# Will this change to a Trainium2 kernel pass its check?

The kernel runs 3 model parts in a row (beit, dsv2, gptneo) on the 8 cores of one Trainium2 chip. It is written with Tile and Bass and kept as a source tree under src/, which a build step joins into one file. The check builds it, runs it in the instruction-level simulator with the race detector on, and compares the outputs with a reference. The source before the change passes.

## The change

~~~diff
--- a/src/beit/attention.py
+++ b/src/beit/attention.py
@@ -1,37 +1,89 @@
 import concourse.bass as bass
 from concourse import mybir
+from src.beit import config
 from src.common.consts import first_column
-from src.beit import config
 ALU = mybir.AluOpType
 ACT = mybir.ActivationFunctionType
 AX = mybir.AxisListType
+TURNED = (3, 7)
+ON_ACT = (0, 2, 4, 6)
 def load(nc, t, ins):
     bias = ins["beit_pos_bias"]
     for h in range(2):
         row = bias[h:h + 1, 0:config.HANKEL]
         windows = bass.AP(tensor=row.tensor, offset=row.offset, ap=[[1, 128], [1, config.HANKEL]])
         nc.scalar.dma_start(t.hank[:, h, :], windows)
-def run(nc, arena, c, t):
+def scores(nc, arena, c, t, s, n):
+    h, i = n // 4, n % 4
+    own, q = slice(h * 64, h * 64 + 64), slice(i * 128, (i + 1) * 128)
+    lo = 384 - 128 * i
+    nc.tensor.matmul(arena.bank(n % 3), c.flip[:], t.hank[:, h, lo:lo + 512], start=True, stop=False)
+    nc.tensor.matmul(arena.bank(n % 3), t.qT[own, q], t.kT[own, :], start=False, stop=True).then_inc(s.pe, 1)
+def mix(nc, arena, t, s, h):
+    own = slice(h * 64, h * 64 + 64)
+    for r in range(4):
+        mm = nc.tensor.matmul(arena.banks[4 + h][own, :], t.v[:, r, own], t.pt[:, h, r, :], start=r == 0, stop=r == 3)
+    mm.then_inc(s.pe, 1)
+def run(nc, arena, c, t, s, at):
+    pe, act, dve, pool = at
     bv = first_column("beit_b_v")
-    for h in range(2):
+    nc.tensor.wait_ge(s.dve, dve)
+    nc.tensor.wait_ge(s.act, act)
+    scores(nc, arena, c, t, s, 0)
+    scores(nc, arena, c, t, s, 1)
+    of_scores = {0: pe + 1, 1: pe + 2}
+    pe += 2
+    evac = {}
+    for n in range(8):
+        h, i = n // 4, n % 4
+        sb, pn, m = arena.bank(n % 3), t.p[:, n % 3, :], t.small[:, 8 + 4 * n:12 + 4 * n]
+        nc.vector.wait_ge(s.pe, of_scores[n])
+        nc.vector.tensor_reduce(m[:, 0:1], sb, AX.X, ALU.max, negate=True).then_inc(s.dve, 1)
+        nc.scalar.wait_ge(s.dve, dve + 1)
+        nc.scalar.activation(pn, sb, ACT.Exp, bias=m[:, 0:1], scale=1.0, accum_out=m[:, 1:2]).then_inc(s.act, 1)
+        nc.vector.wait_ge(s.act, act + 1)
+        nc.vector.reciprocal(m[:, 2:3], m[:, 1:2]).then_inc(s.dve, 1)
+        nc.vector.wait_ge(s.dve, dve + 2)
+        nc.vector.tensor_scalar(pn, pn, m[:, 2:3], None, ALU.mult).then_inc(s.dve, 1)
+        dve, act = dve + 3, act + 1
+        nc.tensor.wait_ge(s.dve, dve)
+        if n >= 2:
+            nc.tensor.wait_ge(*evac[n - 2])
+        tp = arena.bank16(TURNED[n % 2])
+        for r in range(4):
+            turn = nc.tensor.transpose(tp[:, r * 128:(r + 1) * 128], pn[:, r * 128:(r + 1) * 128], c.eye[:])
+        turn.then_inc(s.pe, 1)
+        pe += 1
+        of_turn = pe
+        if n + 2 < 8:
+            scores(nc, arena, c, t, s, n + 2)
+            pe += 1
+            of_scores[n + 2] = pe
+        if n == 5:
+            nc.tensor.wait_ge(*evac[3])
+            nc.tensor.wait_ge(*evac[2])
+            mix(nc, arena, t, s, 0)
+            pe += 1
+            of_mix = pe
+        dst, src = t.pt[:, h, :, i * 128:(i + 1) * 128], tp[:, 0:512].rearrange("p (r t) -> p r t", r=4)
+        if n in ON_ACT:
+            nc.scalar.wait_ge(s.pe, of_turn)
+            nc.scalar.copy(dst, src).then_inc(s.act, 1)
+            act += 1
+            evac[n] = (s.act, act)
+        else:
+            nc.vector.wait_ge(s.pe, of_turn)
+            nc.vector.tensor_copy(dst, src).then_inc(s.dve, 1)
+            dve += 1
+            evac[n] = (s.dve, dve)
+    nc.tensor.wait_ge(*evac[6])
+    nc.tensor.wait_ge(*evac[7])
+    mix(nc, arena, t, s, 1)
+    pe += 1
+    for h, ready in ((0, of_mix), (1, pe)):
         own = slice(h * 64, h * 64 + 64)
-        for i in range(4):
-            n = h * 4 + i
-            s, pn = arena.bank(n % 2), t.p[:, n % 3, :]
-            m = t.small[:, 8 + 4 * n:12 + 4 * n]
-            lo = 384 - 128 * i
-            nc.tensor.matmul(s, c.flip[:], t.hank[:, h, lo:lo + 512], start=True, stop=False)
-            nc.tensor.matmul(s, t.qT[own, i * 128:(i + 1) * 128], t.kT[own, :], start=False, stop=True)
-            nc.vector.tensor_reduce(m[:, 0:1], s, AX.X, ALU.max, negate=True)
-            nc.scalar.activation(pn, s, ACT.Exp, bias=m[:, 0:1], scale=1.0, accum_out=m[:, 1:2])
-            nc.vector.reciprocal(m[:, 2:3], m[:, 1:2])
-            nc.vector.tensor_scalar(pn, pn, m[:, 2:3], None, ALU.mult)
-            tp = arena.bank16(2 + n % 2)
-            for r in range(4):
-                nc.tensor.transpose(tp[:, r * 128:(r + 1) * 128], pn[:, r * 128:(r + 1) * 128], c.eye[:])
-            nc.vector.tensor_copy(t.pt[:, h, :, i * 128:(i + 1) * 128], tp[:, 0:512].rearrange("p (r t) -> p r t", r=4))
-        for r in range(4):
-            nc.tensor.matmul(arena.banks[4][own, :], t.v[:, r, own], t.pt[:, h, r, :], start=r == 0, stop=r == 3)
-        nc.scalar.activation(t.mixT[own, :], arena.banks[4][own, :], ACT.Identity,
-                             bias=c.cols_a[own, bv:bv + 1], scale=1.0)
+        nc.scalar.wait_ge(s.pe, ready)
+        nc.scalar.activation(t.mixT[own, :], arena.banks[4 + h][own, :], ACT.Identity,
+                             bias=c.cols_a[own, bv:bv + 1], scale=1.0).then_inc(s.act, 1)
+    return pe, act + 2, dve, pool
 
--- /dev/null
+++ b/src/beit/loads.py
@@ -0,0 +1,11 @@
+X, WQ, WK, WV, WO, WUP, WDN = 0, 4, 5, 6, 7, 8, 9
+END = 10
+def tiles(ap):
+    return ap.rearrange("(k p) n -> p k n", p=128)
+def loads(t, ins):
+    x = [(t.x[:, i, :], ins["beit_x"][i * 128:(i + 1) * 128, :]) for i in range(4)]
+    w = (("wq", "w_q"), ("wk", "w_k"), ("wv", "w_v"), ("wo", "w_o"), ("wup", "w_up"), ("wdn", "w_down"))
+    return x + [(getattr(t, a)[:], tiles(ins["beit_" + b][:, :])) for a, b in w]
+def tensors(t):
+    return [t.x, t.wq, t.wk, t.wv, t.wo, t.wup, t.wdn]
+
--- a/src/beit/mlp.py
+++ b/src/beit/mlp.py
@@ -1,9 +1,6 @@
 from concourse import mybir
 from src.common.consts import first_column
 ACT = mybir.ActivationFunctionType
-def load(nc, t, ins):
-    nc.sync.dma_start(t.wup[:], ins["beit_w_up"][:, :].rearrange("(k p) n -> p k n", p=128))
-    nc.sync.dma_start(t.wdn[:], ins["beit_w_down"][:, :].rearrange("(k p) n -> p k n", p=128))
 def up(nc, arena, c, t):
     b = first_column("beit_b_up")
     for m in range(4):
--- a/src/beit/norm_in.py
+++ b/src/beit/norm_in.py
@@ -1,27 +1,40 @@
 from concourse import mybir
+from src.beit.loads import X
 from src.common.consts import first_column
-from src.common.norms import inv_sqrt, row_stats
+from src.common.sems import RING
 ALU = mybir.AluOpType
 ACT = mybir.ActivationFunctionType
-def load(nc, t, ins):
-    for i in range(4):
-        nc.sync.dma_start(t.x[:, i, :], ins["beit_x"][i * 128:(i + 1) * 128, :])
-def run(nc, arena, c, t):
+ON_ACT = (2, 3, 6, 7)
+def run(nc, arena, c, t, s):
     g, b = first_column("beit_g_a"), first_column("beit_b_a")
     for i in range(4):
-        row_stats(nc, t.stats[:, i, :, :], t.aggr[:, i, :], t.x[:, i, :])
-        inv_sqrt(nc, t.small[:, i:i + 1], t.aggr[:, i, 1:2], c.eps6[:])
-        nc.vector.tensor_scalar(t.h[:, i, :], t.x[:, i, :], t.aggr[:, i, 0:1], t.small[:, i:i + 1],
-                                ALU.subtract, ALU.mult)
+        nc.vector.wait_ge(s.ring[(X + i) % RING], 16 * ((X + i) // RING + 1))
+        nc.vector.bn_stats(t.stats[:, i, 0, :], t.x[:, i, 0:512])
+        nc.vector.bn_stats(t.stats[:, i, 1, :], t.x[:, i, 512:1024]).then_inc(s.dve, 1)
+        nc.vector.wait_ge(s.dve, 2 * i + 1)
+        nc.vector.bn_aggr(t.aggr[:, i, :], t.stats[:, i, :, :]).then_inc(s.dve, 1)
+        nc.scalar.wait_ge(s.dve, 2 * i + 2)
+        nc.scalar.activation(t.small[:, i:i + 1], t.aggr[:, i, 1:2], ACT.Ln, bias=c.eps6[:]).then_inc(s.act, 1)
+        nc.scalar.wait_ge(s.act, 2 * i + 1)
+        nc.scalar.activation(t.small[:, i:i + 1], t.small[:, i:i + 1], ACT.Exp, scale=-0.5).then_inc(s.act, 1)
+        centre, sem = (nc.vector, s.dve) if i == 3 else (nc.gpsimd, s.pool)
+        centre.wait_ge(s.act, 2 * i + 2)
+        centre.tensor_scalar(t.h[:, i, :], t.x[:, i, :], t.aggr[:, i, 0:1], t.small[:, i:i + 1],
+                             ALU.subtract, ALU.mult).then_inc(sem, 1)
+        nc.tensor.wait_ge(sem, 9 if i == 3 else i + 1)
         for k in range(8):
             out = arena.bank16(k // 2)[:, (k % 2) * 512 + i * 128:(k % 2) * 512 + (i + 1) * 128]
-            nc.tensor.transpose(out, t.h[:, i, k * 128:(k + 1) * 128], c.eye[:])
+            turn = nc.tensor.transpose(out, t.h[:, i, k * 128:(k + 1) * 128], c.eye[:])
+            if i == 3 and k % 2:
+                turn.then_inc(s.pe, 1)
     for k in range(8):
         src = arena.bank16(k // 2)[:, (k % 2) * 512:(k % 2 + 1) * 512]
-        if k % 2:
-            nc.scalar.activation(t.hT[:, k, :], src, ACT.Identity, bias=c.cols_a[:, b + k:b + k + 1],
-                                 scale=c.cols_a[:, g + k:g + k + 1])
+        gain, bias = c.cols_a[:, g + k:g + k + 1], c.cols_a[:, b + k:b + k + 1]
+        if k in ON_ACT:
+            nc.scalar.wait_ge(s.pe, 1 + k // 2)
+            nc.scalar.activation(t.hT[:, k, :], src, ACT.Identity, bias=bias, scale=gain).then_inc(s.act, 1)
         else:
-            nc.vector.tensor_scalar(t.hT[:, k, :], src, c.cols_a[:, g + k:g + k + 1], c.cols_a[:, b + k:b + k + 1],
-                                    ALU.mult, ALU.add)
+            nc.vector.wait_ge(s.pe, 1 + k // 2)
+            nc.vector.tensor_scalar(t.hT[:, k, :], src, gain, bias, ALU.mult, ALU.add).then_inc(s.dve, 1)
+    return 4, 12, 13, 3
 
--- a/src/beit/out_proj.py
+++ b/src/beit/out_proj.py
@@ -5,7 +5,6 @@
 ALU = mybir.AluOpType
 ACT = mybir.ActivationFunctionType
 def load(nc, t, ins, pid):
-    nc.sync.dma_start(t.wo[:], ins["beit_w_o"][:, :].rearrange("(k p) n -> p k n", p=128))
     nc.scalar.dma_start(t.bob[:], ins["beit_b_o"][:].partition_broadcast(64))
     nc.scalar.dma_start(t.xown[:], ins["beit_x"][bass.ds(pid * 64, 64), :])
 def residual(nc, t, ins):
--- a/src/beit/qkv.py
+++ b/src/beit/qkv.py
@@ -1,21 +1,38 @@
 from concourse import mybir
 from src.beit import config
+from src.beit.loads import WK, WQ, WV
+from src.beit.norm_in import ON_ACT
 from src.common.consts import first_column
+from src.common.sems import RING
 ALU = mybir.AluOpType
 ACT = mybir.ActivationFunctionType
-def load(nc, t, ins):
-    for name, w in (("beit_w_q", t.wq), ("beit_w_k", t.wk), ("beit_w_v", t.wv)):
-        nc.sync.dma_start(w[:], ins[name][:, :].rearrange("(k p) n -> p k n", p=128))
-def run(nc, arena, c, t):
+def values(nc, arena, t, r):
+    for k in range(8):
+        mm = nc.tensor.matmul(arena.bank(6)[:, r * 128:(r + 1) * 128], t.hT[:, k, r * 128:(r + 1) * 128], t.wv[:, k, :],
+                              start=k == 0, stop=k == 7)
+    return mm
+def run(nc, arena, c, t, s, at):
+    pe, act, dve, pool = at
     bq, bk = first_column("beit_b_q"), first_column("beit_b_k")
-    for bank, w in ((4, t.wq), (5, t.wk)):
-        for k in range(8):
-            nc.tensor.matmul(arena.bank(bank), w[:, k, :], t.hT[:, k, :], start=k == 0, stop=k == 7)
+    for n in (WQ, WK):
+        nc.tensor.wait_ge(s.ring[n % RING], 16 * (n // RING + 1))
+    for k in range(8):
+        on_act = sum(j in ON_ACT for j in range(k + 1))
+        nc.tensor.wait_ge(s.act, act - 4 + on_act)
+        nc.tensor.wait_ge(s.dve, dve - 4 + k + 1 - on_act)
+        for bank, w in ((4, t.wq), (5, t.wk)):
+            mm = nc.tensor.matmul(arena.bank(bank), w[:, k, :], t.hT[:, k, :], start=k == 0, stop=k == 7)
+            if k == 7:
+                mm.then_inc(s.pe, 1)
+    nc.vector.wait_ge(s.pe, pe + 1)
+    nc.vector.tensor_scalar(t.qT[:], arena.bank(4), c.cols_a[:, bq:bq + 1], config.SCALE, ALU.add, ALU.mult).then_inc(s.dve, 1)
+    nc.scalar.wait_ge(s.pe, pe + 2)
+    nc.scalar.activation(t.kT[:], arena.bank(5), ACT.Identity, bias=c.cols_a[:, bk:bk + 1], scale=1.0).then_inc(s.act, 1)
+    nc.tensor.wait_ge(s.ring[WV % RING], 16 * (WV // RING + 1))
     for r in range(4):
-        for k in range(8):
-            nc.tensor.matmul(arena.bank(6)[:, r * 128:(r + 1) * 128], t.hT[:, k, r * 128:(r + 1) * 128], t.wv[:, k, :],
-                             start=k == 0, stop=k == 7)
-    nc.vector.tensor_scalar(t.qT[:], arena.bank(4), c.cols_a[:, bq:bq + 1], config.SCALE, ALU.add, ALU.mult)
-    nc.scalar.activation(t.kT[:], arena.bank(5), ACT.Identity, bias=c.cols_a[:, bk:bk + 1], scale=1.0)
-    nc.vector.tensor_copy(t.v[:, :, :], arena.bank(6).rearrange("p (r e) -> p r e", r=4))
+        mm = values(nc, arena, t, r)
+    mm.then_inc(s.pe, 1)
+    nc.scalar.wait_ge(s.pe, pe + 3)
+    nc.scalar.copy(t.v[:, :, :], arena.bank(6).rearrange("p (r e) -> p r e", r=4)).then_inc(s.act, 1)
+    return pe + 3, act + 2, dve + 1, pool
 
--- /dev/null
+++ b/src/common/sems.py
@@ -0,0 +1,10 @@
+RING = 24
+class Sems:
+    def __init__(self, tc):
+        self.pe, self.act, self.dve, self.pool, self.sp = (tc.alloc_semaphore(n) for n in ("pe", "act", "dve", "pool", "sp"))
+        self.ring = [tc.alloc_semaphore(f"ring{i}") for i in range(RING)]
+def settle(done, s, at, tensors):
+    for sem, value in zip((s.pe, s.act, s.dve, s.pool), at):
+        if value:
+            done.setdefault((sem, value), []).extend(x[:] for x in tensors)
+
--- /dev/null
+++ b/src/common/stream.py
@@ -0,0 +1,8 @@
+from src.common.sems import RING
+def issue(nc, s, loads, first, last):
+    for n in range(first, last):
+        dst, src = loads[n]
+        if n >= RING:
+            nc.sync.wait_ge(s.ring[n % RING], 16 * (n // RING))
+        nc.sync.dma_start(dst, src).then_inc(s.ring[n % RING], 16)
+
--- a/src/schedule.py
+++ b/src/schedule.py
@@ -7,7 +7,8 @@
 from src.beit import out_proj as b_out
 from src.beit import plan as b_plan
 from src.beit import qkv as b_qkv
-from src.common import consts
+from src.beit import loads as b_loads
+from src.common import consts, stream
 from src.dsv2 import attention as d_attention
 from src.dsv2 import config as d_config
 from src.dsv2 import experts as d_experts
@@ -27,13 +28,15 @@
 from src.gptneo import weights as g_weights
 from src.common.arena import BF16, Arena, Names
 from src.common.exchange import exchange
+from src.common.sems import Sems, settle
 def run(tc, ins, outs):
     nc = tc.nc
     arena = Arena(nc)
     c = Names(arena, consts.TABLE)
     pid = nc.partition_id()
     consts.build(nc, c)
-    t = beit(tc, nc, arena, c, ins, outs, pid)
+    s = Sems(tc)
+    t = beit(tc, nc, arena, c, s, ins, outs, pid)
     d = dsv2(tc, nc, arena, c, ins, outs, pid, t)
     gptneo(tc, nc, arena, c, ins, outs, d)
 def gptneo(tc, nc, arena, c, ins, outs, d):
@@ -79,18 +82,24 @@
     exchange(tc, rows[:, :].rearrange("(a p) c -> p a c", p=128), d.y1n[:], repeat="R p a c -> S p a (R c)")
     nc.sync.dma_start(outs[1][:, :], rows[:, :])
     return d
-def beit(tc, nc, arena, c, ins, outs, pid):
+def beit(tc, nc, arena, c, s, ins, outs, pid):
     t = Names(arena, b_plan.TABLE)
-    b_norm.load(nc, t, ins)
+    nc.scalar.preload_act_table_set("natural_log_exp_and_others")
+    loads = b_loads.loads(t, ins)
+    with tc.tile_critical(name="beit_loads", done={(s.sp, 1): [x[:] for x in b_loads.tensors(t)]}):
+        stream.issue(nc, s, loads, 0, b_loads.END)
+        nc.sync.nop().then_inc(s.sp, 1)
     consts.load_columns(nc, arena, c, ins, "a", 7)
-    b_qkv.load(nc, t, ins)
     b_attention.load(nc, t, ins)
     b_out.load(nc, t, ins, pid)
-    b_mlp.load(nc, t, ins)
-    b_norm.run(nc, arena, c, t)
-    b_qkv.run(nc, arena, c, t)
+    done = {}
+    with tc.tile_critical(name="beit_in", done=done):
+        at = b_norm.run(nc, arena, c, t, s)
+        at = b_qkv.run(nc, arena, c, t, s, at)
+        at = b_attention.run(nc, arena, c, t, s, at)
+        settle(done, s, at, [t.x, t.h, t.hT, t.stats, t.aggr, t.small, t.wq, t.wk, t.wv, t.qT, t.kT, t.v, t.p, t.pt, t.mixT, t.hank,
+                             c.eye, c.flip, c.cols_a, c.eps6, *arena.banks])
     b_out.residual(nc, t, ins)
-    b_attention.run(nc, arena, c, t)
     exchange(tc, t.mixr[:], t.mixT[:], rearrange="R p (S c) -> S p R c")
     b_out.run(nc, arena, c, t)
     exchange(tc, t.hall[:].rearrange("p r k c -> p r (k c)"), t.hs[:].rearrange("p k c -> p (k c)"), repeat="R p c -> S p R c")
~~~

## Review

The change replaces automatic ordering in norm_in, qkv and attention with hand-written semaphores inside tile_critical, and the diff builds t from b_plan.TABLE. Which offsets and byte lengths does src/beit/plan.py give t.p, t.pt, t.h, t.hT, t.wo and the rest, and which tiles share bytes?

~~~text
$ cat -n src/beit/plan.py | sed -n '1,60p'
1	from src.common.arena import BF16, F32
2	TABLE = {
3	    "beit.wq": ("early", 0, [128, 8, 128], BF16),
4	    "beit.wk": ("early", 2048, [128, 8, 128], BF16),
5	    "beit.wv": ("early", 4096, [128, 8, 128], BF16),
6	    "beit.wo": ("early", 6144, [128, 8, 1024], BF16),
7	    "beit.wup": ("early", 22528, [128, 8, 512], BF16),
8	    "beit.wdn": ("early", 30720, [128, 4, 1024], BF16),
9	    "beit.hank": ("early", 38912, [128, 2, 896], BF16),
10	    "beit.x": ("down", 0, [128, 4, 1024], BF16),
11	    "beit.h": ("down", 8192, [128, 4, 1024], BF16),
12	    "beit.hT": ("down", 16384, [128, 8, 512], BF16),
13	    "beit.qT": ("down", 24576, [128, 512], BF16),
14	    "beit.kT": ("down", 25600, [128, 512], BF16),
15	    "beit.v": ("down", 26624, [128, 4, 128], BF16),
16	    "beit.mixT": ("down", 27648, [128, 512], BF16),
17	    "beit.pt": ("down", 8192, [128, 2, 4, 512], BF16),
18	    "beit.p": ("act", 0, [128, 3, 512], BF16),
19	    "beit.x1": ("down", 16384, [64, 1024], F32),
20	    "beit.hn": ("down", 20480, [64, 1024], BF16),
21	    "beit.lsa": ("down", 22528, [64, 1024], BF16),
22	    "beit.bob": ("act", 0, [64, 1024], BF16),
23	    "beit.xown": ("act", 8192, [64, 1024], BF16),
24	    "beit.xres": ("act", 3072, [64, 1024], F32),
25	    "beit.mixr": ("act", 7168, [128, 8, 64], BF16),
26	    "beit.hs": ("act", 8192, [128, 8, 64], BF16),
27	    "beit.x1bT": ("act", 9216, [128, 8, 64], F32),
28	    "beit.hall": ("down", 0, [128, 8, 8, 64], BF16),
29	    "beit.ysrc": ("down", 8192, [128, 8, 8, 64], BF16),
30	    "beit.yall": ("down", 16384, [128, 8, 8, 64], BF16),
31	    "beit.hid": ("down", 24576, [128, 4, 512], BF16),
32	    "beit.y0T": ("act", 11264, [128, 2, 8, 64], BF16),
33	    "beit.h0T": ("act", 8192, [128, 8, 64], BF16),
34	    "beit.y0": ("act", 0, [64, 1024], BF16),
35	    "beit.sq": ("act", 2048, [128, 512], BF16),
36	    "beit.rinv": ("act", 13312, [128, 64], F32),
37	    "beit.stats": ("act", 13568, [128, 4, 2, 6], F32),
38	    "beit.aggr": ("act", 13760, [128, 4, 2], F32),
39	    "beit.small": ("act", 13824, [128, 64], F32),
40	    "beit.bls": ("act", 14080, [128, 8], F32),
41	}
~~~

The table gives t.p act bytes 0 to 3072 and t.bob act bytes 0 to 2048; t.pt and t.h both begin at down 8192. The out_proj.py hunk keeps the bob and xown loads ahead of beit_in, while the schedule hunk puts b_out.residual behind attention. Does residual read t.bob, and what does it write?

~~~text
$ cat -n src/beit/out_proj.py | sed -n '1,50p'
1	import concourse.bass as bass
2	from concourse import mybir
3	from src.common.consts import first_column
4	from src.common.norms import inv_sqrt, row_stats
5	ALU = mybir.AluOpType
6	ACT = mybir.ActivationFunctionType
7	def load(nc, t, ins, pid):
8	    nc.sync.dma_start(t.wo[:], ins["beit_w_o"][:, :].rearrange("(k p) n -> p k n", p=128))
9	    nc.scalar.dma_start(t.bob[:], ins["beit_b_o"][:].partition_broadcast(64))
10	    nc.scalar.dma_start(t.xown[:], ins["beit_x"][bass.ds(pid * 64, 64), :])
11	def residual(nc, t, ins):
12	    nc.scalar.dma_start(t.lsa[:], ins["beit_ls_a"][:].partition_broadcast(64))
13	    nc.gpsimd.tensor_tensor(t.xres[:], t.bob[:], t.lsa[:], ALU.mult)
14	    nc.gpsimd.tensor_tensor(t.xres[:], t.xres[:], t.xown[:], ALU.add)
15	def run(nc, arena, c, t):
16	    g, b = first_column("beit_g_m"), first_column("beit_b_m")
17	    bd, ls = first_column("beit_b_down"), first_column("beit_ls_m")
18	    for n in range(2):
19	        out = arena.bank(5 + n, rows=64)
20	        for k in range(8):
21	            nc.tensor.matmul(out, t.mixr[:, k, :], t.wo[:, k, n * 512:(n + 1) * 512], start=k == 0, stop=k == 7)
22	        cols = slice(n * 512, (n + 1) * 512)
23	        nc.vector.tensor_tensor(t.x1[:, cols], out, t.lsa[:, cols], ALU.mult)
24	        nc.vector.tensor_tensor(t.x1[:, cols], t.x1[:, cols], t.xres[:, cols], ALU.add)
25	    row_stats(nc, t.stats[0:64, 0, :, :], t.aggr[0:64, 0, :], t.x1[:])
26	    inv_sqrt(nc, t.small[0:64, 0:1], t.aggr[0:64, 0, 1:2], c.eps6[0:64, :])
27	    nc.vector.tensor_scalar(t.hn[:], t.x1[:], t.aggr[0:64, 0, 0:1], t.small[0:64, 0:1], ALU.subtract, ALU.mult)
28	    tp = arena.bank16(7)
29	    for k in range(8):
30	        nc.tensor.transpose(tp[:, k * 64:(k + 1) * 64], t.hn[:, k * 128:(k + 1) * 128], c.eye[0:64, 0:64])
31	    for k in range(8):
32	        nc.vector.tensor_scalar(t.hs[:, k, :], tp[:, k * 64:(k + 1) * 64], c.cols_a[:, g + k:g + k + 1],
33	                                c.cols_a[:, b + k:b + k + 1], ALU.mult, ALU.add)
34	    nc.vector.tensor_tensor(t.bls[:], c.cols_a[:, bd:bd + 8], c.cols_a[:, ls:ls + 8], ALU.mult)
35	    xt = arena.bank(0)
36	    for k in range(8):
37	        nc.tensor.transpose(xt[:, k * 64:(k + 1) * 64], t.x1[:, k * 128:(k + 1) * 128], c.eye32[0:64, 0:64])
38	    for k in range(8):
39	        nc.scalar.activation(t.x1bT[:, k, :], xt[:, k * 64:(k + 1) * 64], ACT.Identity, bias=t.bls[:, k:k + 1], scale=1.0)
~~~

Yes: out_proj.py line 13 reads t.bob and writes t.xres, now behind the attention that writes t.p over act bytes 0 to 3072. How do Arena and Names, imported by schedule.py from src/common/arena.py, hand out tiles, and is an older tile in overlapping bytes released or kept?

~~~text
$ grep -rnE . src/common/arena.py
1:from concourse import mybir
2:BF16, F32 = mybir.dt.bfloat16, mybir.dt.float32
3:P = 128
4:BASE, END = 16640, 229344
5:REGIONS = {
6:    "const": (0, 10240),
7:    "gate": (10240, 28160),
8:    "up": (38400, 28160),
9:    "down": (66560, 28672),
10:    "attn": (95232, 29696),
11:    "raw": (124928, 30720),
12:    "early": (155648, 42496),
13:    "act": (198144, 14560),
14:}
15:assert all(a + n <= END - BASE for a, n in REGIONS.values())
16:class Arena:
17:    def __init__(self, nc):
18:        self.nc = nc
19:        slab = nc.alloc_sbuf_tensor("arena", [P, END - BASE - 64], mybir.dt.uint8)
20:        assert slab is not None
21:        self.banks = [nc.alloc_psum_tensor(f"bank{i}", [P, 512], F32) for i in range(8)]
22:    def place(self, name, region, at, shape, dtype=BF16):
23:        first, room = REGIONS[region]
24:        size = (2 if dtype == BF16 else 4)
25:        for n in shape[1:]:
26:            size *= n
27:        assert at % 32 == 0 and at + size <= room, f"{name}: {at} + {size} bytes in {region} of {room}"
28:        return self.nc.alloc_sbuf_tensor_at(name, list(shape), dtype, offset=BASE + first + at)
29:    def bank(self, i, cols=512, rows=P):
30:        return self.banks[i][0:rows, 0:cols]
31:    def bank16(self, i):
32:        return self.banks[i][:, :].bitcast(BF16)
33:class Names:
34:    def __init__(self, arena, table):
35:        for name, (region, at, shape, dtype) in table.items():
36:            setattr(self, name.split(".")[1], arena.place(name, region, at, shape, dtype))
~~~

arena.py lines 22 to 28 place each tensor at a fixed address with no release, so overlaps are plain aliasing. Hazards named: bob overwritten by p before residual; pt over h; done lists; semaphore counts; PSUM banks. What in lib/concourse reports a read whose bytes belong to another tensor, and where is tile_critical handled?

~~~text
$ grep -rnE 'def tile_critical|another tensor|stale|overwritten by|uninitiali[sz]ed|owner|unwritten|clobber' lib/concourse
(library or docs, not printed)
~~~

The grep did not show a reader-of-foreign-bytes report, but pointed to tile_critical at lib/concourse/tile_rust.pyi lines 849 and following. Does that text say how accesses inside a critical are ordered with earlier and later instructions on aliased tensors, and what the done argument covers?

~~~text
$ cat -n lib/concourse/tile_rust.pyi | sed -n '845,915p'
(library or docs, not printed)
~~~

Those stub lines gave the signature and not the ordering; that stays open. Following the same name and the aliasing found in arena.py, do the documents under docs state how a critical's accesses are ordered, what done means, and what the simulator does with a read of overlapping bytes another tensor wrote?

~~~text
$ grep -rnE 'tile_critical|done=|alloc_sbuf_tensor_at|overlap.*(tensor|address|byte)|last written|another tensor|other tensor|bad read|BadRead' docs
(library or docs, not printed)
~~~

The documents state this: 02-tile.md lines 118 to 160 describe critical sections. By line 154, for a section with done=, two tensors put on common bytes with alloc_sbuf_tensor_at under different names, neither through a self-built SBTensorHandle, have their accesses ordered at a body's edges and outside it as if they were overlapping parts of one tensor. With done= given, do lines 115 to 172 order the bob load, the p writes and the later residual, and when is the list refused or voided?

~~~text
$ cat -n docs/trainium-docs/programming-models/02-tile.md | sed -n '116,170p'
(library or docs, not printed)
~~~

Lines 153 to 154 settle ordering: p writes wait for the bob load, residual waits for beit_in, so residual reads p's bytes without a race. Item 2 opens another hazard: beit_loads lists wo, wup and wdn under s.sp, raised by a nop. Do lines 170 to 200 bear on that, or on aliases in item 5?

~~~text
$ cat -n docs/trainium-docs/programming-models/02-tile.md | sed -n '171,200p'
(library or docs, not printed)
~~~

Items 3 to 13 say nothing that would make SP's nop wait for DMA completion, so by item 2 wo, wup and wdn stay open. Residual's read of bob bytes written as p is ordered; does the simulator in lib/concourse check which tensor last wrote the bytes that a read touches?

~~~text
$ grep -rnE '(different|wrong|other|another|overlapping|aliased?) (tensor|alloc|memloc|memory location).*(read|wrote|writ)|(read|wrote|writ)[a-z]* .*(through|by|of|as) (a |an )?(different|other|another|overlapping|alias)|[Uu]ninit.*read|read.*[Uu]ninit|last_writer|[Ss]hadow.*(read|write)' lib/concourse
(library or docs, not printed)
~~~

The pattern did not show a last-writer check; it pointed to check_uninitialized_reads in lib/concourse/bass_interp_rust.pyi at lines 453, 465, 1131 and timeline_sim.py at 176. Do the documents say whether that check knows tensors or only bytes, and what the race detector does with a DMA whose completion nobody waited for?

~~~text
$ grep -rnE 'check_uninitialized|[Uu]ninitiali[sz]ed (read|SBUF|PSUM|mem)|never.written|unwritten|(now|then) holds another|race detector.*(DMA|tensor|alias)|(DMA|alias).*race detector' docs
(library or docs, not printed)
~~~

These docs lines did not answer whether the uninitialized check knows tensors; that stays open. The grep before that pointed to bass_interp_rust.pyi. Does that file describe, around its names for check_uninitialized_reads, initialized bytes, tensor lifetimes or races, how a read of aliased bytes or an unawaited DMA is judged?

~~~text
$ grep -rnE 'uninit|initiali[sz]ed|alias|race|tensor_(life|owner|claim)|claim|stale|poison|nan' lib/concourse/bass_interp_rust.pyi
(library or docs, not printed)
~~~

Lines read show residual taking t.bob after t.p covered its bytes; the wait for wo, wup and wdn stays open. Does the check report the overwritten read, the unawaited loads, or a plain mismatch?

## Verdict

1. The change puts norm_in, qkv and attention into one tile_critical section, beit_in, and moves b_out.residual from before attention to after that section.
2. plan.py line 22 puts bob at act bytes 0 to 2048, line 18 puts p at act bytes 0 to 3072. arena.py line 28 places both at fixed addresses, and the diff leaves plan.py alone.
3. Before, residual (out_proj.py line 13) read bob before attention wrote p. Now b_out.load fills bob, attention writes t.p[:, n % 3, :] over it, and residual then reads bob. Tile's rule for aliases orders these accesses, so this is no race: residual reads softmax rows in place of the output bias. xown at act 8192 and xres at 3072 lie outside p.
4. pt lies on h (down 8192). PE transposes h before qkv and attention, and each pt copy waits for a later transpose, so this is closed. Score bank (n + 2) % 3 is refilled behind the wait on dve after softmax n, which covers the readers of n - 1. The norm counts 4, 12, 13, 3 add up in the diff, and no wait precedes its producer in a cycle.
5. Open: beit_loads lists wo, wup and wdn at s.sp 1, raised by a nop that waits for no DMA. The diff adds no ring wait for them, so a data race is possible.
6. The heaviest risk is step 3: bob's bytes are p's when read. Whether the simulator names this or shows a mismatch was not seen; a bad read is likely.

Forecast: bad read.

## The check

~~~text
tile_stack_beit_dsv2_gptneo.py: 36 modules, 984 lines
E   concourse.bass_interp.WorkerFailure: Worker process crashed during simulation: 2 (exit code 1), 4 (exit code 1), 5 (exit code 1)
E   Worker 2 raised RuntimeError: Attempt to read data for sbuf tensor timed_kernel/beit.bob_143 (id: 38) accessed memory that's potentially conflicting with
E     - timed_kernel/beit.p_139 (debug: Some(OpDebugInfo(OpDebugInfoData { op_name: None, tensorizer_id: None, filename: Some("tile_stack_beit_dsv2_gptneo.py"), lineno: Some(31), bass_funcname: Some("common_arena__Arena.place"), kernel_name: Some("test_tile_stack_beit_dsv2_gptneo:timed_kernel"), 
E    [len(self.mem_ids) = 125]
E   caused by RuntimeError: in instruction I-529: OpDebugInfo(OpDebugInfoData { op_name: None, tensorizer_id: None, filename: Some("tile_stack_beit_dsv2_gptneo.py"), lineno: Some(330), bass_funcname: Some("beit_out_proj__residual"), kernel_name: Some("test_tile_stack_beit_dsv2_gptneo:timed_kernel"), 
E   (The other workers' errors are in this exception's `raised`, and on stderr.)
1 failed
~~~

## Finding the cause

The run named the hazard of step 3: residual's read of beit.bob meets bytes last written through beit.p, raised at instruction I-529. The bytes at act 11264, given to y0T in plan.py line 32, look free for bob. Which tensors in src/ lie in region act, and does any other one touch 11264 to 13312?

~~~text
$ grep -rnE '"act", ?[0-9]|place\(|y0T|\.bob' src
src/schedule.py:64:    exchange(tc, d.resid[:].rearrange("p r k c -> p r (k c)"), t.y0T[:].rearrange("p d (s k) c -> p (d s) (k c)", k=2), rearrange="R p S c -> S p R c")
src/common/arena.py:22:    def place(self, name, region, at, shape, dtype=BF16):
src/common/arena.py:36:            setattr(self, name.split(".")[1], arena.place(name, region, at, shape, dtype))
src/beit/plan.py:18:    "beit.p": ("act", 0, [128, 3, 512], BF16),
src/beit/plan.py:22:    "beit.bob": ("act", 0, [64, 1024], BF16),
src/beit/plan.py:23:    "beit.xown": ("act", 8192, [64, 1024], BF16),
src/beit/plan.py:24:    "beit.xres": ("act", 3072, [64, 1024], F32),
src/beit/plan.py:25:    "beit.mixr": ("act", 7168, [128, 8, 64], BF16),
src/beit/plan.py:26:    "beit.hs": ("act", 8192, [128, 8, 64], BF16),
src/beit/plan.py:27:    "beit.x1bT": ("act", 9216, [128, 8, 64], F32),
src/beit/plan.py:32:    "beit.y0T": ("act", 11264, [128, 2, 8, 64], BF16),
src/beit/plan.py:33:    "beit.h0T": ("act", 8192, [128, 8, 64], BF16),
src/beit/plan.py:34:    "beit.y0": ("act", 0, [64, 1024], BF16),
src/beit/plan.py:35:    "beit.sq": ("act", 2048, [128, 512], BF16),
src/beit/plan.py:36:    "beit.rinv": ("act", 13312, [128, 64], F32),
src/beit/plan.py:37:    "beit.stats": ("act", 13568, [128, 4, 2, 6], F32),
src/beit/plan.py:38:    "beit.aggr": ("act", 13760, [128, 4, 2], F32),
src/beit/plan.py:39:    "beit.small": ("act", 13824, [128, 64], F32),
src/beit/plan.py:40:    "beit.bls": ("act", 14080, [128, 8], F32),
src/beit/finish.py:11:        nc.vector.scalar_tensor_tensor(t.y0T[:, 0, k, :], y[:, k * 64:(k + 1) * 64], c.cols_a[:, ls + k:ls + k + 1],
src/beit/finish.py:13:    nc.vector.tensor_tensor(t.sq[:], t.y0T[:, 0, :, :].rearrange("p k t -> p (k t)"),
src/beit/finish.py:14:                            t.y0T[:, 0, :, :].rearrange("p k t -> p (k t)"), ALU.mult)
src/beit/finish.py:15:    nc.gpsimd.tensor_copy(t.y0T[:, 1, :, :], t.y0T[:, 0, :, :])
src/beit/finish.py:20:    nc.vector.tensor_tensor(t.h0T[:, :, :], t.y0T[:, 0, :, :], t.rinv[:, :].unsqueeze(1).broadcast_to([128, 8, 64]), ALU.mult)
src/beit/finish.py:24:        nc.tensor.transpose(tp[0:64, k * 128:(k + 1) * 128], t.y0T[:, 0, k, :], c.eye[:])
src/beit/out_proj.py:8:    nc.scalar.dma_start(t.bob[:], ins["beit_b_o"][:].partition_broadcast(64))
src/beit/out_proj.py:12:    nc.gpsimd.tensor_tensor(t.xres[:], t.bob[:], t.lsa[:], ALU.mult)
src/dsv2/plan.py:35:    "dsv2.v": ("act", 3072, [128, 3, 256], BF16),
src/dsv2/plan.py:36:    "dsv2.p": ("act", 4608, [128, 3, 384], BF16),
src/dsv2/plan.py:37:    "dsv2.mix": ("act", 6912, [128, 2, 384], BF16),
src/dsv2/plan.py:38:    "dsv2.xg": ("act", 9216, [128, 2, 384], BF16),
src/dsv2/plan.py:39:    "dsv2.sq": ("act", 13312, [128, 384], BF16),
src/dsv2/plan.py:40:    "dsv2.rst": ("act", 0, [128, 384], F32),
src/dsv2/plan.py:41:    "dsv2.ssrow": ("act", 1536, [1, 384], F32),
src/dsv2/plan.py:42:    "dsv2.sil": ("act", 3072, [128, 2, 384], BF16),
src/dsv2/plan.py:43:    "dsv2.prod": ("act", 4608, [128, 2, 384], BF16),
src/dsv2/plan.py:44:    "dsv2.y1T": ("act", 6912, [128, 2, 384], BF16),
src/dsv2/plan.py:45:    "dsv2.y1n": ("act", 9216, [128, 3, 256], BF16),
src/build.py:20:    return SRC.parent / (module.replace(".", "/") + ".py")
src/build.py:47:        self.prefix = "" if name == "src.main" else name.removeprefix("src.").replace(".", "_") + "__"
(44 lines in all)
~~~

The message settles the cause as bob under p. The open hazard of wo, wup and wdn also matters for a patch that must pass the whole check. Does check.log hold further errors, warnings or race lines beyond the bob read?

~~~text
$ grep -rnE 'RuntimeError|RaceCondition|SemaphoreRace|arning|conflicting|raised' check.log
17:RuntimeError: in instruction I-529: OpDebugInfo(OpDebugInfoData { op_name: None, tensorizer_id: None, filename: Some("tile_stack_beit_dsv2_gptneo.py"), lineno: Some(330), bass_funcname: Some("beit_out_proj__residual"), kernel_name: Some("test_tile_stack_beit_dsv2_gptneo:timed_kerne
33:RuntimeError: Attempt to read data for sbuf tensor timed_kernel/beit.bob_143 (id: 38) accessed memory that's potentially conflicting with
37:RuntimeError: in instruction I-529: OpDebugInfo(OpDebugInfoData { op_name: None, tensorizer_id: None, filename: Some("tile_stack_beit_dsv2_gptneo.py"), lineno: Some(330), bass_funcname: Some("beit_out_proj__residual"), kernel_name: Some("test_tile_stack_beit_dsv2_gptneo:timed_kerne
53:RuntimeError: Attempt to read data for sbuf tensor timed_kernel/beit.bob_143 (id: 38) accessed memory that's potentially conflicting with
57:RuntimeError: in instruction I-529: OpDebugInfo(OpDebugInfoData { op_name: None, tensorizer_id: None, filename: Some("tile_stack_beit_dsv2_gptneo.py"), lineno: Some(330), bass_funcname: Some("beit_out_proj__residual"), kernel_name: Some("test_tile_stack_beit_dsv2_gptneo:timed_kerne
73:RuntimeError: Attempt to read data for sbuf tensor timed_kernel/beit.bob_143 (id: 38) accessed memory that's potentially conflicting with
90:E   Worker 2 raised RuntimeError: Attempt to read data for sbuf tensor timed_kernel/beit.bob_143 (id: 38) accessed memory that's potentially conflicting with
93:E   caused by RuntimeError: in instruction I-529: OpDebugInfo(OpDebugInfoData { op_name: None, tensorizer_id: None, filename: Some("tile_stack_beit_dsv2_gptneo.py"), lineno: Some(330), bass_funcname: Some("beit_out_proj__residual"), kernel_name: Some("test_tile_stack_beit_dsv2_gptn
94:E   (The other workers' errors are in this exception's `raised`, and on stderr.)
~~~

The first grep showed y0T, written in finish.py lines 11 and 15, as the tile of plan.py on act 11264 to 13312; four of its 44 lines were cut off. The log held the bob read as its error. Does moving bob to 11264 let the check pass, or does the wait for wo, wup and wdn then surface?

The message names residual's read of beit.bob, whose bytes were last written through beit.p. plan.py line 22 places bob at act 0 to 2048 and line 18 places p at act 0 to 3072. b_out.load fills bob, then attention in beit_in writes softmax rows through t.p, then out_proj.py line 12 reads bob. Before the change residual was called ahead of attention, so bob was consumed before p arrived. The schedule hunk, which calls b_out.residual after the beit_in section, set it off. Tile orders the aliases, so this is no race but foreign content. In plan.py, act 11264 to 13312 belongs to y0T alone, which finish.py lines 11 and 15 write; x1bT ends at 9216 + 2048 = 11264 and rinv starts at 13312.

~~~diff
--- a/src/beit/plan.py
+++ b/src/beit/plan.py
@@ -19,7 +19,7 @@
     "beit.x1": ("down", 16384, [64, 1024], F32),
     "beit.hn": ("down", 20480, [64, 1024], BF16),
     "beit.lsa": ("down", 22528, [64, 1024], BF16),
-    "beit.bob": ("act", 0, [64, 1024], BF16),
+    "beit.bob": ("act", 11264, [64, 1024], BF16),
     "beit.xown": ("act", 8192, [64, 1024], BF16),
     "beit.xres": ("act", 3072, [64, 1024], F32),
     "beit.mixr": ("act", 7168, [128, 8, 64], BF16),
~~~

The read of bob at residual should no longer conflict with p, and the outputs should likely match. The remaining risk is a race report on wo, wup or wdn, since the s.sp nop proves no completed DMA.

~~~text
tile_stack_beit_dsv2_gptneo.py: 36 modules, 984 lines
Relative error of output 0 in the simulator: 3.508e-03
Relative error of output 1 in the simulator: 6.215e-03
Relative error of output 2 in the simulator: 6.606e-03
1 passed
~~~

## Why

In src/beit/plan.py, beit.bob and beit.p both began at act 0, over 2048 and 3072 bytes. b_out.load fills bob, and attention writes softmax rows through t.p. The change put attention ahead of b_out.residual, which multiplies bob by lsa and so met bytes last written through p. The failing run names beit.bob as conflicting with beit.p, in beit_out_proj__residual. The patch altered only bob's offset, to act 11264, and the check then passed, which bears this cause out. That run reported no race on wo, wup or wdn, which the verdict had left open.

Sharing act bytes held while residual read bob before attention wrote p, failed once attention came first, and residual after attention held when bob and p had separate bytes.

Read before the verdict: src/beit/plan.py:1-60, src/beit/out_proj.py:1-50, lib/concourse/tile_rust.pyi:845-915, docs/trainium-docs/programming-models/02-tile.md:116-170, docs/trainium-docs/programming-models/02-tile.md:171-200.
